# Will this change to a Trainium2 kernel pass its check?

The kernel runs 3 model parts in a row (gemma1b, dsv2, olmo1) on the 8 cores of one Trainium2 chip. It is written with Tile and Bass and kept as a source tree under src/, which a build step joins into one file. The check builds it, runs it in the instruction-level simulator with the race detector on, and compares the outputs with a reference. The source before the change passes.

## The change

~~~diff
--- a/src/common/ffn.py
+++ b/src/common/ffn.py
@@ -33,6 +33,24 @@
         if i + ring >= len(tiles) and (not split or len(tiles) <= ring):
             s.free(dve, counts[-1], bank, *[second] * bool(wide))
     return counts
+def lift_waiting(nc, s, tiles, depth, gate, up, moving, place, columns):
+    for i in tiles:
+        bank, at = place(i)
+        for w, first in ((gate, at), (up, at + columns)):
+            for k in range(depth):
+                last = nc.tensor.matmul(bank[: w(i, k).shape[-1], first : first + columns], w(i, k), moving(k), start=k == 0, stop=k == depth - 1)
+    return s.pe.up(last)
+def leave_waiting(nc, s, groups, columns, act_fn, act, hidden):
+    ring, counts = act.shape[1], []
+    for j, (bank, tiles, rows) in enumerate(groups):
+        n = len(tiles)
+        got = bank[:rows, : 2 * columns * n].rearrange("p (i w c) -> p i w c", i=n, w=2)
+        lit = act[:rows, j % ring, : columns * n].rearrange("p (i c) -> p i c", i=n)
+        if j >= ring:
+            nc.scalar.wait_ge(s.dve.sem, counts[j - ring])
+        nc.vector.wait_ge(s.act.sem, s.act.up(nc.scalar.activation(lit, got[:, :, 0, :], act_fn)))
+        counts.append(s.dve.up(nc.vector.tensor_tensor(hidden(tiles)[:rows], lit, got[:, :, 1, :], ALU.mult)))
+        s.free(s.dve, counts[-1], bank)
 def lower(nc, s, banks, outs, depth, down, hidden, ready, out, columns, view, halves=None, between=None, beside=None, sent=()):
     pe, sc, dve = s.pe, s.act, s.dve
     ring, freed, last_of = len(banks), [], {}
--- a/src/dsv2/keys.py
+++ b/src/dsv2/keys.py
@@ -2,15 +2,15 @@
 from src.dsv2.config import LATENT_TILES as L
 def rotary(env, m):
     nc, c, b = env.nc, env.c, env.banks
-    with env.lanes.section("dsv2.rotary", [m.latall, m.lv, m.kr, m.kt, c.turn32, c.cos2, c.sin2, b[4]]) as s:
+    with env.lanes.section("dsv2.rotary", [m.latall, m.lv, m.kr, m.kt, c.turn32, c.cos2, c.sin2, b[1]]) as s:
         pe, dve, pool = s.pe, s.dve, s.pool
         raw = m.latall[:, :, L, :]
-        swapped = pe.up(nc.tensor.matmul(b[4][:, :256], c.turn32[:, :], raw, start=True, stop=True))
+        swapped = pe.up(nc.tensor.matmul(b[1][:, :256], c.turn32[:, :], raw, start=True, stop=True))
         wide, order = (lambda ap: ap.rearrange("p (c j) -> p c j", c=8)), (lambda ap: ap.rearrange("p (j c) -> p c j", c=8))
         with_cos = pool.up(nc.gpsimd.tensor_tensor(wide(m.kt[:, 0, :]), raw, order(c.cos2[:]), ALU.mult))
         s.free(pool, pool.up(nc.gpsimd.tensor_copy(m.lv[:].rearrange("p k (c j) -> p c k j", c=8), m.latall[:, :, :L, :])), m.lv)
         nc.vector.wait_ge(pe.sem, swapped)
-        t = dve.up(nc.vector.tensor_tensor(wide(m.kt[:, 1, :]), wide(b[4][:, :256]), order(c.sin2[:]), ALU.mult))
+        t = dve.up(nc.vector.tensor_tensor(wide(m.kt[:, 1, :]), wide(b[1][:, :256]), order(c.sin2[:]), ALU.mult))
         nc.vector.wait_ge(dve.sem, t)
         nc.vector.wait_ge(pool.sem, with_cos)
         for h in range(2):
@@ -19,7 +19,7 @@
 def prepare(env, m):
     env.nc.gpsimd.memset(m.kr[:], 0.0)
 def run(env, m):
-    nc, b = env.nc, [env.banks[i] for i in (5, 6, 7, 4)]
+    nc, b = env.nc, [env.banks[i] for i in (2, 4, 5, 6)]
     with env.lanes.section("dsv2.keys", [m.latall, m.lv, m.lift, m.kn, m.v, *b]) as s:
         pe, act = s.pe, s.act
         for h in range(2):
--- a/src/dsv2/queries.py
+++ b/src/dsv2/queries.py
@@ -2,13 +2,14 @@
 from src.common.consts import ACT, ALU
 from src.dsv2.config import GEMMA_TILES as G, SCALE, TILES
 ORDER = (2, 0, 1)
+BANK = {2: 3, 0: 5, 1: 6}
 def products(env, m):
     nc, b = env.nc, env.banks
-    with env.lanes.section("dsv2.queries", [m.yall, m.wq, m.wqr, *b[:3]]) as s:
+    with env.lanes.section("dsv2.queries", [m.yall, m.wq, m.wqr, *(b[i] for i in BANK.values())]) as s:
         for n in ORDER:
             for k in range(G):
                 w = m.wqr[:, k, :] if n == 2 else m.wq[:, k, 192 * n : 192 * n + 128]
-                last = nc.tensor.matmul(b[n][:, :256], w, m.yall[:, :, k, :], start=k == 0, stop=k == G - 1)
+                last = nc.tensor.matmul(b[BANK[n]][:, :256], w, m.yall[:, :, k, :], start=k == 0, stop=k == G - 1)
             s.pe.up(last)
 def squares(env, m):
     with env.lanes.section("dsv2.squares", [m.yall, m.sqall]) as s:
@@ -22,20 +23,20 @@
     return s.pe.up(last)
 def turn(env, m):
     nc, c, b = env.nc, env.c, env.banks
-    uses = [m.q, m.t, m.sqall, m.rsq, c.turn32, c.cos2, c.sin2, c.weights2, c.eps, *b[:4], b[7]]
+    uses = [m.q, m.t, m.sqall, m.rsq, c.turn32, c.cos2, c.sin2, c.weights2, c.eps, b[0], *(b[i] for i in BANK.values()), b[7]]
     with env.lanes.section("dsv2.turn", uses) as s:
         pe, act, dve, pool = s.pe, s.act, s.dve, s.pool
         wide, order = (lambda ap: ap.rearrange("p (c j) -> p c j", c=8)), (lambda ap: ap.rearrange("p (j c) -> p c j", c=8))
-        got = act.up(nc.scalar.activation(m.q[:, 2, :], b[2][:, :256], ACT.Copy, scale=SCALE))
+        got = act.up(nc.scalar.activation(m.q[:, 2, :], b[BANK[2]][:, :256], ACT.Copy, scale=SCALE))
         sums = _roots(env, s, m, b[7])
         nc.tensor.wait_ge(act.sem, got)
-        swapped = pe.up(nc.tensor.matmul(b[3][:, :256], c.turn32[:, :], m.q[:, 2, :], start=True, stop=True))
+        swapped = pe.up(nc.tensor.matmul(b[0][:, :256], c.turn32[:, :], m.q[:, 2, :], start=True, stop=True))
         nc.gpsimd.wait_ge(act.sem, got)
         with_cos = pool.up(nc.gpsimd.tensor_tensor(wide(m.t[:, 0, :]), wide(m.q[:, 2, :]), order(c.cos2[:]), ALU.mult))
         nc.vector.wait_ge(pe.sem, swapped)
-        t = dve.up(nc.vector.tensor_tensor(wide(m.t[:, 1, :]), wide(b[3][:, :256]), order(c.sin2[:]), ALU.mult))
+        t = dve.up(nc.vector.tensor_tensor(wide(m.t[:, 1, :]), wide(b[0][:, :256]), order(c.sin2[:]), ALU.mult))
         for n in (0, 1):
-            act.up(nc.scalar.activation(m.q[:, n, :], b[n][:, :256], ACT.Copy, scale=SCALE))
+            act.up(nc.scalar.activation(m.q[:, n, :], b[BANK[n]][:, :256], ACT.Copy, scale=SCALE))
         root = norms.root(nc, s, m.rsq[:], b[7][:, 0:2], c.eps[:, 4:5], (pe, sums), scale=1.0 / 2048)
         nc.vector.wait_ge(dve.sem, t)
         nc.vector.wait_ge(pool.sem, with_cos)
--- a/src/gemma1b/ffn.py
+++ b/src/gemma1b/ffn.py
@@ -4,12 +4,14 @@
 TILES_ROWS = [(i, rows) for i, (_, rows) in enumerate(HIDDEN_TILES)]
 AT = [at for at, _ in HIDDEN_TILES]
 ROWS = [rows for _, rows in HIDDEN_TILES]
+MORE = 8 * (OWN - FIRST)
+WAIT = {0: (0, 1), 1: (2, 3), 2: (4, 5), 4: (6,)}
+def _weights(m):
+    gate = lambda i, k: m.gate[:, k, AT[i] : AT[i] + ROWS[i]]
+    return gate, lambda i, k: m.up0[:, k, AT[i] : AT[i] + ROWS[i]] if k < LATE else m.up1[:, k - LATE, AT[i] : AT[i] + ROWS[i]]
 def _lift(nc, s, m, banks, tiles, hid, moving, columns, between=None):
     return ffn.lift(
-        nc, s, banks, tiles, TILES,
-        lambda i, k: m.gate[:, k, AT[i] : AT[i] + ROWS[i]],
-        lambda i, k: m.up0[:, k, AT[i] : AT[i] + ROWS[i]] if k < LATE else m.up1[:, k - LATE, AT[i] : AT[i] + ROWS[i]],
-        moving,
+        nc, s, banks, tiles, TILES, *_weights(m), moving,
         ACT.Gelu_apprx_tanh, lambda i: m.act[:, i, :], lambda i: hid[: ROWS[i], i, :], columns, between=between,
     )
 def _lower(nc, s, m, banks, outs, hid, out, ready, columns, halves=None, between=None):
@@ -28,12 +30,17 @@
         ready = _lift(nc, s, m, b[0:3], TILES_ROWS, m.hida, lambda k: m.hall[:, :, k, :], 8 * FIRST, between=lambda i: early(s, i))
         out = ffn.in_halves(SPLIT, m.parta0, m.parta1)
         _lower(nc, s, m, b[3:7], range(TILES), m.hida, out, ready, 8 * FIRST, (SPLIT, m.parta0, m.parta1), lambda i: late(s, i))
-def lift_piece(env, m, first, last, banks=(0, 1, 2)):
-    nc, lanes, b = env.nc, env.lanes, [env.banks[i] for i in banks]
-    with lanes.section("gemma.lift", [m.hallc, m.gate, m.up0, m.up1, m.act, m.hidb, *b[: min(3, last - first)]]) as s:
-        _lift(nc, s, m, b[0:3], TILES_ROWS[first:last], m.hidb, lambda k: m.hallc[:, :, k, :], 8 * (OWN - FIRST))
+def lift_waiting(env, m, *tiles):
+    place = {i: (env.banks[b], 2 * MORE * j) for b, group in WAIT.items() for j, i in enumerate(group)}
+    banks = {id(place[i][0]): place[i][0] for i in tiles}.values()
+    with env.lanes.section("gemma.lift", [m.hallc, m.gate, m.up0, m.up1, *banks]) as s:
+        ffn.lift_waiting(env.nc, s, tiles, TILES, *_weights(m), lambda k: m.hallc[:, :, k, :], place.get, MORE)
+def leave_waiting(env, m):
+    groups = [(env.banks[b], tiles, ROWS[tiles[-1]]) for b, tiles in WAIT.items()]
+    with env.lanes.section("gemma.leave", [m.act, m.hidb, *(bank for bank, _, _ in groups)]) as s:
+        ffn.leave_waiting(env.nc, s, groups, MORE, ACT.Gelu_apprx_tanh, m.act, lambda tiles: m.hidb[:, tiles[0] : tiles[-1] + 1, :])
 def lower_piece(env, m, first, last):
     nc, lanes, b = env.nc, env.lanes, env.banks
     with lanes.section("gemma.lower", [m.hidb, (m.down0, m.down1)[first // SPLIT], (m.down0, m.down1)[(last - 1) // SPLIT], m.partb, *b[3 : 3 + min(3, last - first)]]) as s:
-        _lower(nc, s, m, b[3:6], range(first, last), m.hidb, lambda n: m.partb[:, :, n, :], (), 8 * (OWN - FIRST))
+        _lower(nc, s, m, b[3:6], range(first, last), m.hidb, lambda n: m.partb[:, :, n, :], (), MORE)
 
--- a/src/gemma1b/fold.py
+++ b/src/gemma1b/fold.py
@@ -1,28 +1,25 @@
 from src.common import ffn, norms
 from src.common.consts import ALU, gain
 from src.gemma1b.config import FIRST, OWN, SPLIT, TILES
-def run(env, m, second, out):
-    start(env, m, second)
-    finish(env, m, second, out)
+PARTS = ((0, SPLIT), (SPLIT, TILES))
 def _view(m, second):
     a, z = (FIRST, OWN) if second else (0, FIRST)
     return z - a, m.fsq[:, :, : z - a], m.fold[:, :, : z - a]
-def start(env, m, second):
-    nc, c, bank = env.nc, env.c, env.banks[7]
+def start(env, m, part=None):
+    nc, c, second = env.nc, env.c, part is None
     t, sq, yg = _view(m, second)
-    parts = [(0, TILES, m.sumsb)] if second else [(0, SPLIT, m.sumsa0), (SPLIT, TILES, m.sumsa1)]
-    with env.lanes.section("gemma.fold", [*(sums for _, _, sums in parts), m.fold, m.fsq, c.ident, c.gain, bank]) as s:
+    (a, z), sums, bank = ((0, TILES), m.sumsb, env.banks[7]) if second else (PARTS[part], (m.sumsa0, m.sumsa1)[part], env.banks[7 - part])
+    with env.lanes.section("gemma.fold", [sums, m.fold, m.fsq, c.ident, c.gain, bank]) as s:
         s.warm()
-        for first, last, sums in parts:
-            full = ffn.fold(nc, s.pe, c.ident, bank[:, first * t : last * t], lambda r: sums[:, r, :, :])
-        y = bank[:, : TILES * t].rearrange("p (n t) -> p n t", n=TILES)
+        full = ffn.fold(nc, s.pe, c.ident, bank[:, : (z - a) * t], lambda r: sums[:, r, :, :])
+        y = bank[:, : (z - a) * t].rearrange("p (n t) -> p n t", n=z - a)
         nc.scalar.wait_ge(s.pe.sem, full)
-        got = s.act.up(norms.squares(nc, sq, y))
+        got = s.act.up(norms.squares(nc, sq[:, a:z, :], y))
         s.free(s.act, got, m.fsq)
         nc.vector.wait_ge(s.act.sem, got)
-        s.dve.up(nc.vector.tensor_tensor(yg, y, norms.over_tokens(gain(c, "gemma1b_g_m2"), t), ALU.mult))
+        s.dve.up(nc.vector.tensor_tensor(yg[:, a:z, :], y, norms.over_tokens(gain(c, "gemma1b_g_m2")[:, a:z], t), ALU.mult))
 def finish(env, m, second, out):
-    nc, c, bank = env.nc, env.c, env.banks[6]
+    nc, c, bank = env.nc, env.c, env.banks[6 if second else 5]
     t, sq, yg = _view(m, second)
     x1 = m.x1b if second else m.x1
     with env.lanes.section("gemma.folded", [m.fold, m.fsq, m.rs2, x1, out, c.ones, c.eps, bank]) as s:
--- a/src/schedule.py
+++ b/src/schedule.py
@@ -96,8 +96,14 @@
     d_keys.prepare(env, d)
     tensors, keys = d_layer.fold_kv(env, d)
     more, queries = d_layer.fold_q(env, d)
-    early = lambda s, i: keys(s, range(2 * i - 10, 2 * i - 8)) if i > 4 else None
-    late = lambda s, i: keys(s, [i + 4]) if i < 5 else queries(s, range(FOLDED)) if i == 8 else None
+    early = lambda s, i: keys(s, range(2 * i - 8, 2 * i - 6)) if i > 3 else None
+    def late(s, i):
+        if i < 3:
+            keys(s, [i + 6])
+        elif i == 3:
+            env.nc.scalar.preload_act_table_set(LOG_EXP)
+        else:
+            queries(s, [i - 4])
     g_ffn.first(env, g, (*tensors, *more), early, late)
 def dsv2_attention(env, d, g, o):
     nc, tc, stream = env.nc, env.tc, env.stream
@@ -108,18 +114,22 @@
         stream.sent(env.lanes)
         stream.gate()
         stream.batch(lifts[0])
-        g_ffn.lift_piece(env, g, 0, 4)
-        nc.scalar.preload_act_table_set(LOG_EXP)
-        g_fold.run(env, g, False, d.y0a)
+        g_ffn.lift_waiting(env, g, 0)
+        g_fold.start(env, g, 0)
+        g_ffn.lift_waiting(env, g, 1)
+        g_fold.start(env, g, 1)
+        g_fold.finish(env, g, False, d.y0a)
+        g_ffn.lift_waiting(env, g, 2)
         r.gather(2, d.y0a[:])
         d_latent.run(env, d)
         r.gather(3, d.lat[:])
         stream.sent(env.lanes)
         stream.gate()
         stream.run([load] for load in lifts[1:3])
+        g_ffn.lift_waiting(env, g, 3, 4, 5, 6)
         d_layer.fold_rest(env, d, range(FOLDED, GEMMA_TILES))
         nc.scalar.preload_act_table_set(GELU)
-        g_ffn.lift_piece(env, g, 4, 7, banks=(3, 4, 6))
+        g_ffn.leave_waiting(env, g)
         d_ffn.prepare(env, d.up1)
         d_ffn.prepare_lower(env, d)
         stream.batch(lifts[3])
@@ -157,7 +167,7 @@
     more = o_layer.loads(env, o)
     stream.run((more["k"][:2], more["k"][2:]))
     env.nc.scalar.preload_act_table_set(LOG_EXP)
-    g_fold.start(env, g, True)
+    g_fold.start(env, g)
     d_ffn.pack_more(env, d)
     g_fold.finish(env, g, True, env.c.y0t)
     env.nc.scalar.preload_act_table_set(SILU)
~~~

## Review

The diff moves lift_piece work into waiting PSUM banks and reorders late() calls in src/schedule.py. From the schedule hunks: in which order do the sections run between gemma first and the leave?

~~~text
$ cat -n src/schedule.py | sed -n '75,154p'
75	        g_scores.run(env, g)
76	        setup.load_rest(nc, env.ins, env.c, t)
77	        g_mix.run(env, g)
78	        r.scatter(1, g.yhead0[:])
79	        r.scatter(2, g.yhead1[:])
80	        stream.sent(env.lanes)
81	        stream.gate()
82	        stream.batch(lifts[2])
83	        g_attn_out.run(env, g)
84	        r.gather(3, g.h2[:])
85	        stream.sent(env.lanes, [g.pause])
86	        r.gather(4, g.h2c[:])
87	        ffn.warm(env, env.banks[7], g.gate, 5)
88	        setup.fill_rest(nc, env.lanes, env.arena, env.c, t)
89	def gemma_ffn(env, g, d):
90	    stream = env.stream
91	    stream.gate()
92	    down0, down1 = g_layer.lower_loads(env, g)
93	    more = d_layer.attention_loads(env, d)
94	    stream.run(([more["w_kv"]], down0, down1, [more["w_q"]], [more["w_lift"]], more["w_o"]))
95	    d_ffn.prepare(env, d.gate0, d.gate1, d.up0)
96	    d_keys.prepare(env, d)
97	    tensors, keys = d_layer.fold_kv(env, d)
98	    more, queries = d_layer.fold_q(env, d)
99	    early = lambda s, i: keys(s, range(2 * i - 10, 2 * i - 8)) if i > 4 else None
100	    late = lambda s, i: keys(s, [i + 4]) if i < 5 else queries(s, range(FOLDED)) if i == 8 else None
101	    g_ffn.first(env, g, (*tensors, *more), early, late)
102	def dsv2_attention(env, d, g, o):
103	    nc, tc, stream = env.nc, env.tc, env.stream
104	    lifts = d_layer.lift_loads(env, d)
105	    with Round(tc, [g.sumsa0[:], g.sumsa1[:], d.yall[:], d.latall[:]]) as r:
106	        r.scatter(0, g.parta0[:])
107	        r.scatter(1, g.parta1[:])
108	        stream.sent(env.lanes)
109	        stream.gate()
110	        stream.batch(lifts[0])
111	        g_ffn.lift_piece(env, g, 0, 4)
112	        nc.scalar.preload_act_table_set(LOG_EXP)
113	        g_fold.run(env, g, False, d.y0a)
114	        r.gather(2, d.y0a[:])
115	        d_latent.run(env, d)
116	        r.gather(3, d.lat[:])
117	        stream.sent(env.lanes)
118	        stream.gate()
119	        stream.run([load] for load in lifts[1:3])
120	        d_layer.fold_rest(env, d, range(FOLDED, GEMMA_TILES))
121	        nc.scalar.preload_act_table_set(GELU)
122	        g_ffn.lift_piece(env, g, 4, 7, banks=(3, 4, 6))
123	        d_ffn.prepare(env, d.up1)
124	        d_ffn.prepare_lower(env, d)
125	        stream.batch(lifts[3])
126	        nc.scalar.preload_act_table_set(LOG_EXP)
127	        d_queries.squares(env, d)
128	        d_queries.products(env, d)
129	        d_queries.turn(env, d)
130	        d_keys.rotary(env, d)
131	        d_keys.run(env, d)
132	    env.nc.gpsimd.tensor_copy(env.c.y0t[:, :, :OWN], d.y0a[:])
133	    d_scores.run(env, d)
134	def dsv2_out(env, d, g, o):
135	    stream = env.stream
136	    with Round(env.tc, [d.sumsx[:], d.sums0[:], d.sums1[:], d.hall2a[:], d.hall2b[:], g.sumsb[:]]) as r:
137	        d_mix.start(env, d)
138	        r.scatter(0, d.partx[:])
139	        d_mix.products(env, d, 0)
140	        r.scatter(1, d.part0[:])
141	        d_mix.products(env, d, 1)
142	        r.scatter(2, d.part1[:])
143	        g_ffn.lower_piece(env, g, 0, 4)
144	        d_attn_out.run(env, d, False)
145	        r.gather(3, d.h2a[:])
146	        g_ffn.lower_piece(env, g, 4, 9)
147	        r.scatter(5, g.partb[:])
148	        d_attn_out.run(env, d, True)
149	        r.gather(4, d.h2b[:])
150	        stream.sent(env.lanes, [g.pause])
151	        env.nc.scalar.preload_act_table_set(SILU)
152	        d_ffn.lift(env, d)
153	def dsv2_ffn(env, d, g, o):
154	    stream = env.stream
~~~

The order runs from the first gemma FFN through latent, fold_rest and the leave, with queries, rotary and keys after it; users of banks between them are not shown. From d_layer.fold_kv, fold_q and fold_rest at lines 97, 98 and 120: which tiles do the keys and queries callbacks touch, and with which engine and counts?

~~~text
$ cat -n src/dsv2/layer.py | sed -n '1,70p'
1	from src.common.consts import ACT, ALU, gain
2	from src.common.stream import pieces
3	from src.dsv2.config import GEMMA_TILES as G, TILES
4	def rows(env, name):
5	    return env.ins["dsv2_" + name].rearrange("(k p) n -> p k n", p=128)
6	def attention_loads(env, m):
7	    loads = {name: (w, rows(env, name)) for w, name in ((m.wkv, "w_kv"), (m.wq, "w_q"), (m.lift, "w_lift"))}
8	    loads["w_o"] = pieces(m.wo, rows(env, "w_o"), (1,))
9	    return loads
10	def _fold(nc, s, m, c, w, k, freed, parts):
11	    g = lambda k: gain(c, "dsv2_g_a")[:, k : k + 1]
12	    if k + G < TILES:
13	        term = m.wtmp[:, k % 2, : w.shape[2]]
14	        if k - 2 in freed:
15	            nc.scalar.wait_ge(s.dve.sem, freed[k - 2])
16	        nc.vector.wait_ge(s.act.sem, s.act.up(nc.scalar.activation(term, w[:, k + G, :], ACT.Copy, scale=g(k + G))))
17	    for to, columns in parts:
18	        if k + G < TILES:
19	            ins = nc.vector.scalar_tensor_tensor(to, columns(w[:, k, :]), g(k), columns(term), ALU.mult, ALU.add)
20	        else:
21	            ins = nc.vector.tensor_scalar(to, columns(w[:, k, :]), g(k), None, ALU.mult)
22	        freed[k] = s.dve.up(ins)
23	def fold_kv(env, m):
24	    freed = {}
25	    def work(s, tiles):
26	        for k in tiles:
27	            rotary = m.wkr[:, k, :].rearrange("p (r e) -> p r e", r=2), lambda ap: ap[:, 512:576].unsqueeze(1).to_broadcast([128, 2, 64])
28	            _fold(env.nc, s, m, env.c, m.wkv, k, freed, [(m.wkv[:, k, :512], lambda ap: ap[:, :512]), rotary])
29	    return (m.wkv, m.wkr, m.wtmp, env.c.gain), work
30	def fold_q(env, m):
31	    freed = {}
32	    heads = lambda ap: ap.rearrange("p (h e) -> p h e", h=2)
33	    def work(s, tiles):
34	        for k in tiles:
35	            rotary = heads(m.wqr[:, k, :]), lambda ap: heads(ap)[:, :, 128:192]
36	            _fold(env.nc, s, m, env.c, m.wq, k, freed, [(heads(m.wq[:, k, :])[:, :, :128], lambda ap: heads(ap)[:, :, :128]), rotary])
37	    return (m.wq, m.wqr, m.wtmp, env.c.gain), work
38	def fold_rest(env, m, tiles):
39	    tensors, work = fold_q(env, m)
40	    with env.lanes.section("dsv2.fold_q", tensors) as s:
41	        work(s, tiles)
42	def lift_loads(env, m):
43	    out = []
44	    for name, tensors in (("w_gate", (m.gate0, m.gate1)), ("w_up", (m.up0, m.up1))):
45	        for i, t in enumerate(tensors):
46	            out.append((t, rows(env, name)[:, 8 * i : 8 * i + 8, :], t[:, : 8 * 684].rearrange("p (k n) -> p k n", k=8)))
47	    return out
48	def lower_loads(env, m):
49	    out = []
50	    for i, t in enumerate((m.down0, m.down1)):
51	        down = env.ins["dsv2_w_down"][:, 1024 * i : 1024 * i + 1024]
52	        out.append([(t, down[:640, :].rearrange("(k p) n -> p k n", p=128), t[:, :5, :]), (t, down[640:, :], t[:44, 5, :])])
53	    return out
~~~

The helper ffn.lift_waiting and the callbacks early and late are named in the diff. Where does src/common/ffn.py call between, and what do lift and lower wait for?

~~~text
$ cat -n src/common/ffn.py | sed -n '1,80p'
1	from src.common.consts import ALU
2	def lift(nc, s, banks, tiles, depth, gate, up, moving, act_fn, act, hidden, columns, split=0, between=None):
3	    pe, sc, dve = s.pe, s.act, s.dve
4	    ring, counts, fulls = 3 if split else len(banks), [], {}
5	    def products(bank, at, w, m, ks):
6	        for k in ks:
7	            last = nc.tensor.matmul(bank[: w(m, k).shape[-1], at : at + columns], w(m, k), moving(k), start=k == 0, stop=k == depth - 1)
8	        return last
9	    if split:
10	        for ks in (range(split), range(split, depth)):
11	            for i, (m, _) in enumerate(tiles[:ring]):
12	                products(banks[2 * i], 0, gate, m, ks)
13	                last = products(banks[2 * i + 1], 0, up, m, ks)
14	                if ks[-1] == depth - 1:
15	                    fulls[i] = pe.up(last)
16	    for i, (m, rows) in enumerate(tiles):
17	        wide = split and i < ring
18	        bank, second = (banks[2 * i], banks[2 * i + 1]) if wide else (banks[i % ring],) * 2
19	        at = 0 if wide else 256
20	        if not wide:
21	            if i >= ring:
22	                nc.tensor.wait_ge(dve.sem, counts[i - ring])
23	            products(bank, 0, gate, m, range(depth))
24	            fulls[i] = pe.up(products(bank, 256, up, m, range(depth)))
25	        if between:
26	            between(i)
27	        nc.scalar.wait_ge(pe.sem, fulls[i])
28	        if i >= ring:
29	            nc.scalar.wait_ge(dve.sem, counts[i - ring])
30	        lit = sc.up(nc.scalar.activation(act(i % ring)[:rows, :columns], bank[:rows, :columns], act_fn))
31	        nc.vector.wait_ge(sc.sem, lit)
32	        counts.append(dve.up(nc.vector.tensor_tensor(hidden(m), act(i % ring)[:rows, :columns], second[:rows, at : at + columns], ALU.mult)))
33	        if i + ring >= len(tiles) and (not split or len(tiles) <= ring):
34	            s.free(dve, counts[-1], bank, *[second] * bool(wide))
35	    return counts
36	def lower(nc, s, banks, outs, depth, down, hidden, ready, out, columns, view, halves=None, between=None, beside=None, sent=()):
37	    pe, sc, dve = s.pe, s.act, s.dve
38	    ring, freed, last_of = len(banks), [], {}
39	    def product(i, n, k):
40	        last = nc.tensor.matmul(banks[i % ring][:, :columns], down(n, k), hidden(k), start=k == 0, stop=k == depth - 1)
41	        full = pe.up(last) if k == depth - 1 else None
42	        if beside:
43	            next(beside, None)
44	        return full
45	    early = outs[: ring - 1] if ready else ()
46	    for i, n in enumerate(early):
47	        for k in range(depth - 1):
48	            if i == 0:
49	                nc.tensor.wait_ge(dve.sem, ready[min(max(k, 2), depth - 2)])
50	            product(i, n, k)
51	    for i, n in enumerate(outs):
52	        if i >= ring:
53	            line, count = freed[i - ring]
54	            nc.tensor.wait_ge(line.sem, count)
55	        if i == 0 and ready:
56	            nc.tensor.wait_ge(dve.sem, ready[depth - 1])
57	        for k in range(depth - 1 if i < len(early) else 0, depth):
58	            full = product(i, n, k)
59	        bank = banks[i % ring]
60	        if i % 2:
61	            nc.vector.wait_ge(pe.sem, full)
62	            freed.append((dve, dve.up(nc.vector.tensor_copy(out(n), view(bank[:, :columns])))))
63	        else:
64	            nc.scalar.wait_ge(pe.sem, full)
65	            freed.append((sc, sc.up(nc.scalar.copy(out(n), view(bank[:, :columns])))))
66	        last_of[freed[-1][0]] = freed[-1][1]
67	        if halves and n in (halves[0] - 1, outs[-1]):
68	            for line, count in last_of.items():
69	                s.free(line, count, halves[1] if n < halves[0] else halves[2])
70	        elif sent and n == outs[-1]:
71	            for line, count in last_of.items():
72	                s.free(line, count, sent)
73	        if between:
74	            between(i)
75	    for _ in beside or ():
76	        pass
77	    if halves or sent:
78	        for line in last_of:
79	            s.tick(line)
80	def warm(env, bank, weights, count):
~~~

layer.py lines 13 to 16 show the scalar engine writing wtmp slot k % 2 with a wait kept only per closure, and freed is separate for fold_kv and fold_q; ffn.py lines 73 to 74 run late after each copy. How does g_ffn.first pass banks, ready and between, and does anything between key and query folds order the shared wtmp?

~~~text
$ cat -n src/gemma1b/ffn.py | sed -n '1,40p'
1	from src.common import ffn
2	from src.common.consts import ACT
3	from src.gemma1b.config import FIRST, HIDDEN_TILES, LATE, OWN, SPLIT, TILES
4	TILES_ROWS = [(i, rows) for i, (_, rows) in enumerate(HIDDEN_TILES)]
5	AT = [at for at, _ in HIDDEN_TILES]
6	ROWS = [rows for _, rows in HIDDEN_TILES]
7	def _lift(nc, s, m, banks, tiles, hid, moving, columns, between=None):
8	    return ffn.lift(
9	        nc, s, banks, tiles, TILES,
10	        lambda i, k: m.gate[:, k, AT[i] : AT[i] + ROWS[i]],
11	        lambda i, k: m.up0[:, k, AT[i] : AT[i] + ROWS[i]] if k < LATE else m.up1[:, k - LATE, AT[i] : AT[i] + ROWS[i]],
12	        moving,
13	        ACT.Gelu_apprx_tanh, lambda i: m.act[:, i, :], lambda i: hid[: ROWS[i], i, :], columns, between=between,
14	    )
15	def _lower(nc, s, m, banks, outs, hid, out, ready, columns, halves=None, between=None):
16	    down = lambda n, k: m.down0[: ROWS[k], k, 128 * n : 128 * n + 128] if n < SPLIT else m.down1[: ROWS[k], k, 128 * (n - SPLIT) : 128 * (n - SPLIT) + 128]
17	    ffn.lower(
18	        nc, s, banks, outs, len(ROWS), down,
19	        lambda k: hid[: ROWS[k], k, :], ready,
20	        out, columns, lambda bank: bank.rearrange("p (c t) -> p c t", c=8), halves, between,
21	    )
22	def first(env, m, more, early, late):
23	    nc, b = env.nc, env.banks
24	    uses = [m.hall, m.gate, m.up0, m.up1, m.down0, m.down1, m.act, m.hida, m.parta0, m.parta1, *b[:7]]
25	    uses += {id(t): t for t in more}.values()
26	    with env.lanes.section("gemma.ffn", uses) as s:
27	        s.warm()
28	        ready = _lift(nc, s, m, b[0:3], TILES_ROWS, m.hida, lambda k: m.hall[:, :, k, :], 8 * FIRST, between=lambda i: early(s, i))
29	        out = ffn.in_halves(SPLIT, m.parta0, m.parta1)
30	        _lower(nc, s, m, b[3:7], range(TILES), m.hida, out, ready, 8 * FIRST, (SPLIT, m.parta0, m.parta1), lambda i: late(s, i))
31	def lift_piece(env, m, first, last, banks=(0, 1, 2)):
32	    nc, lanes, b = env.nc, env.lanes, [env.banks[i] for i in banks]
33	    with lanes.section("gemma.lift", [m.hallc, m.gate, m.up0, m.up1, m.act, m.hidb, *b[: min(3, last - first)]]) as s:
34	        _lift(nc, s, m, b[0:3], TILES_ROWS[first:last], m.hidb, lambda k: m.hallc[:, :, k, :], 8 * (OWN - FIRST))
35	def lower_piece(env, m, first, last):
36	    nc, lanes, b = env.nc, env.lanes, env.banks
37	    with lanes.section("gemma.lower", [m.hidb, (m.down0, m.down1)[first // SPLIT], (m.down0, m.down1)[(last - 1) // SPLIT], m.partb, *b[3 : 3 + min(3, last - first)]]) as s:
38	        _lower(nc, s, m, b[3:6], range(first, last), m.hidb, lambda n: m.partb[:, :, n, :], (), 8 * (OWN - FIRST))
~~~

The slots and the split of the folds depend on constants named in the diff and in layer.py. What values do GEMMA_TILES, TILES, FOLDED, SPLIT, FIRST, OWN and HIDDEN_TILES have?

~~~text
$ grep -rnE '(^|[ ,])(GEMMA_TILES|TILES|FOLDED|SPLIT|FIRST|OWN|HIDDEN_TILES|LATE|LATENT_TILES)\b.* = |wtmp' src
src/olmo1/config.py:1:WIDTH, TILES, OWN, SEQS = 2048, 16, 6, 48
src/gemma1b/config.py:1:TOKENS, WIDTH, TILES = 384, 1152, 9
src/gemma1b/config.py:3:OWN = 48
src/gemma1b/config.py:4:SPLIT = 5
src/gemma1b/config.py:5:FIRST = 32
src/gemma1b/config.py:7:LATE = 4
src/gemma1b/config.py:9:HIDDEN_TILES = [(m * 128, min(128, HIDDEN - m * 128)) for m in range(7)]
src/dsv2/config.py:1:WIDTH, TILES, OWN = 2048, 16, 32
src/dsv2/config.py:2:SPLIT = 8
src/dsv2/config.py:3:FOLDED = 5
src/dsv2/config.py:4:GEMMA_TILES = 9
src/dsv2/config.py:6:LATENT_TILES = 4
src/dsv2/config.py:9:FIRST = 6
src/dsv2/layer.py:13:        term = m.wtmp[:, k % 2, : w.shape[2]]
src/dsv2/layer.py:29:    return (m.wkv, m.wkr, m.wtmp, env.c.gain), work
src/dsv2/layer.py:37:    return (m.wq, m.wqr, m.wtmp, env.c.gain), work
src/dsv2/plan.py:15:    "wtmp": (A + 39712, [128, 2, 576], F32),
~~~

Sections and s.free decide cross-section orders for the waiting banks and the first fold section. Where are section, free, tick, warm and up defined in the source?

~~~text
$ grep -rnE 'def (section|free|tick|warm|up|sent|__enter__|__exit__)\b|class ' src
src/common/arena.py:5:class Arena:
src/common/stream.py:1:class Stream:
src/common/stream.py:7:    def sent(self, lanes, pause=()):
src/common/order.py:2:class Engine:
src/common/order.py:29:class Engines:
src/common/order.py:36:class Line:
src/common/order.py:49:    def up(self, ins):
src/common/order.py:57:class Section:
src/common/order.py:62:    def __enter__(self):
src/common/order.py:68:    def free(self, line, count, *tensors):
src/common/order.py:71:    def warm(self):
src/common/order.py:73:    def tick(self, line):
src/common/order.py:84:    def __exit__(self, *exc):
src/common/order.py:100:class Lanes:
src/common/order.py:105:    def section(self, name, uses):
src/common/env.py:5:class Env:
src/common/ffn.py:80:def warm(env, bank, weights, count):
src/common/exchange.py:4:class Round:
src/common/exchange.py:7:    def __enter__(self):
src/common/exchange.py:11:    def __exit__(self, *exc):
src/build.py:43:class Module:
src/build.py:112:            self.edit(n.lineno, line.index(n.name.encode(), line.index(b"class " if isinstance(n, ast.ClassDef) else b"def ", n.col_offset) + 4), n.name, self.prefix + n.name)
~~~

wtmp is one fp32 tile with two slots, and 16 TILES with GEMMA_TILES 9 give key tiles 0 to 6 a term; the waits seen so far in ffn.py stand between lines 22 and 31 and between lines 49 and 64. Does order.py add waits inside a section, at up or at free, that could order key tile 6 before query tile 0?

~~~text
$ cat -n src/common/order.py | sed -n '1,80p'
1	ENGINES = {"pe": "tensor", "act": "scalar", "dve": "vector", "pool": "gpsimd"}
2	class Engine:
3	    def __init__(self, engines, line, engine):
4	        self.engines, self.line, self.engine, self.waits = engines, line, engine, []
5	    def wait_ge(self, sem, count):
6	        if self.engines.section:
7	            self.waits.append((sem, count))
8	            self.engines.section.lines[self.line].learn(sem, count)
9	        else:
10	            self.engine.wait_ge(sem, count)
11	    def flush(self):
12	        for sem, count in self.waits:
13	            self.engine.wait_ge(sem, count)
14	        self.waits = []
15	    def __getattr__(self, name):
16	        op = getattr(self.engine, name)
17	        section = self.engines.section
18	        if not section or not callable(op):
19	            return op
20	        def call(*args, **kwargs):
21	            first, self.waits = self.waits[:1], self.waits[1:]
22	            self.flush()
23	            ins = op(*args, **kwargs)
24	            for sem, count in first:
25	                ins.wait_op(sem, count, "sem-ge")
26	            section.lines[self.line].touch(ins, [*args, *kwargs.values()])
27	            return ins
28	        return call if name not in ("lower_ap", "preload_act_table_set") else op
29	class Engines:
30	    def __init__(self, nc):
31	        self.nc, self.section = nc, None
32	        for line, name in ENGINES.items():
33	            setattr(self, name, Engine(self, line, getattr(nc, name)))
34	    def __getattr__(self, name):
35	        return getattr(self.nc, name)
36	class Line:
37	    def __init__(self, section, sem):
38	        self.section, self.sem, self.n = section, sem, 0
39	        self.order, self.open, self.last = {}, [], {}
40	        self.known, self.marks = {}, [{}]
41	    def learn(self, sem, count):
42	        for line in self.section.lines.values():
43	            if line.sem is sem:
44	                seen = {**(line.marks[count] if count <= line.n else {}), line: count}
45	                self.known |= {other: max(n, self.known.get(other, 0)) for other, n in seen.items()}
46	    def touch(self, ins, operands):
47	        self.order[ins.ins.name] = at = len(self.order)
48	        self.open += [(at, x.tensor.name) for x in operands if hasattr(x, "tensor")]
49	    def up(self, ins):
50	        ins.then_inc(self.sem, 1)
51	        self.n += 1
52	        at = self.order.get(ins.ins.name, -1)
53	        self.last |= {name: self.n for i, name in self.open if i <= at}
54	        self.open = [(i, name) for i, name in self.open if i > at]
55	        self.marks.append({**self.known, self: self.n})
56	        return self.n
57	class Section:
58	    def __init__(self, tc, engines, name, sems, uses):
59	        self.tc, self.engines, self.name, self.uses, self.done = tc, engines, name, list(uses), {}
60	        self.lines = {e: Line(self, sems[e]) for e in ENGINES}
61	        self.early = set()
62	    def __enter__(self):
63	        self.pe, self.act, self.dve, self.pool = self.lines.values()
64	        self.ctx = self.tc.tile_critical(name=self.name, done=self.done)
65	        self.ctx.__enter__()
66	        self.engines.section = self
67	        return self
68	    def free(self, line, count, *tensors):
69	        self.done.setdefault((line.sem, count), []).extend(t[:] for t in tensors)
70	        self.early |= {id(t) for t in tensors}
71	    def warm(self):
72	        self.pool.up(self.tc.nc.gpsimd.nop())
73	    def tick(self, line):
74	        engine = getattr(self.engines, next(ENGINES[e] for e in ENGINES if self.lines[e] is line))
75	        engine.wait_ge(line.sem, line.n)
76	        line.up(engine.nop())
77	    def _users(self, name):
78	        users = [(line, line.last[name]) for line in self.lines.values() if name in line.last]
79	        users = users or [(line, line.n) for line in self.lines.values() if line.n]
80	        for line, n in users:
~~~

Of the new waiting banks, 0 and 1 stay occupied across d_latent.run, called at line 115 of schedule.py before the change; 2 and 4 are filled after it. Which banks and which engine order does the latent section use?

~~~text
$ cat -n src/dsv2/latent.py | sed -n '1,60p'
1	from src.common import norms
2	from src.common.consts import ACT, ALU, gain
3	from src.dsv2.config import GEMMA_TILES as G, LATENT_TILES as L, OWN, TILES
4	SHARE = 512 * 1e-6 / 2048
5	def run(env, m):
6	    nc, lanes, c, b = env.nc, env.lanes, env.c, env.banks
7	    uses = [m.y0a, m.sq, m.rs, m.wkv, m.wkr, m.lat, m.latg, m.lsq, m.lrs, c.ones, c.gain, c.eps, b[5], b[6], b[7]]
8	    with lanes.section("dsv2.latent", uses) as s:
9	        s.warm()
10	        pe, act, dve = s.pe, s.act, s.dve
11	        squared = act.up(norms.squares(nc, m.sq[:], m.y0a[:]))
12	        for n in range(L + 1):
13	            for k in range(G):
14	                w = m.wkv[:, k, 128 * n : 128 * n + 128] if n < L else m.wkr[:, k, :]
15	                last = nc.tensor.matmul(b[5][:, OWN * n : OWN * n + OWN], w, m.y0a[:, k, :], start=k == 0, stop=k == G - 1)
16	        down = pe.up(last)
17	        nc.tensor.wait_ge(act.sem, squared)
18	        of_x = pe.up(norms.total(nc, c.ones, b[7][:, :OWN], lambda k: m.sq[:, k % G, :], TILES))
19	        y = b[5][:, : L * OWN].rearrange("p (n t) -> p n t", n=L)
20	        nc.scalar.wait_ge(pe.sem, down)
21	        sq = act.up(norms.squares(nc, m.lsq[:], y))
22	        nc.tensor.wait_ge(act.sem, sq)
23	        total = pe.up(norms.total(nc, c.ones, b[6][:, :OWN], lambda k: m.lsq[:, k, :], L))
24	        nc.vector.wait_ge(pe.sem, of_x)
25	        share = dve.up(nc.vector.tensor_scalar(m.lrs[:], b[7][:, :OWN], SHARE, None, ALU.mult))
26	        nc.vector.wait_ge(pe.sem, total)
27	        nc.vector.wait_ge(dve.sem, share)
28	        both = dve.up(nc.vector.tensor_tensor(m.lrs[:], m.lrs[:], b[6][:, :OWN], ALU.add))
29	        nc.vector.wait_ge(act.sem, sq)
30	        lg = dve.up(nc.vector.tensor_tensor(m.latg[:], y, norms.over_tokens(gain(c, "dsv2_g_c"), OWN), ALU.mult))
31	        root = norms.root(nc, s, m.lrs[:], m.lrs[:], c.eps[:, 3:4], (dve, both))
32	        first = norms.root(nc, s, m.rs[:], b[7][:, :OWN], c.eps[:, 4:5], (dve, share), scale=1.0 / 2048)
33	        nc.vector.wait_ge(act.sem, root)
34	        nc.vector.wait_ge(dve.sem, lg)
35	        dve.up(nc.vector.tensor_tensor(m.lat[:, :L, :], m.latg[:], norms.over_tiles(m.lrs[:], L), ALU.mult))
36	        nc.vector.wait_ge(act.sem, first)
37	        s.free(dve, dve.up(nc.vector.tensor_tensor(m.lat[:, L, :], b[5][:, L * OWN : L * OWN + OWN], m.rs[:], ALU.mult)), m.lat)
38	        s.tick(dve)
~~~

The race detector decides whether an overwrite of wtmp without a wait is reported. Where do the pages describe how it orders two engines?

~~~text
$ grep -rnE '[Rr]ace.?detect|happens.before|vector clock' docs
(library or docs, not printed)
~~~

plan.py line 15 puts wtmp at A + 39712. Where does it put the other dsv2 tiles, the query and key tiles that the changed order touches among them?

~~~text
$ cat -n src/dsv2/plan.py | sed -n '1,60p'
1	from src.common.arena import BF16, CONST, F32, WEIGHT as W, WORK as A
2	TABLE = {
3	    "wkv": (W + 69312, [128, 16, 576], BF16),
4	    "wq": (W + 87744, [128, 16, 384], BF16),
5	    "wqr": (W + 100032, [128, 9, 128], BF16),
6	    "lift": (W + 104128, [128, 4, 512], BF16),
7	    "wo": (W + 108224, [128, 2, 2048], BF16),
8	    "gate0": (W + 116480, [128, 5568], BF16),
9	    "gate1": (W + 127616, [128, 5568], BF16),
10	    "up0": (W, [128, 5568], BF16),
11	    "up1": (W + 11136, [128, 5568], BF16),
12	    "down0": (W + 22272, [128, 6, 1024], BF16),
13	    "down1": (W + 34560, [128, 6, 1024], BF16),
14	    "wkr": (A + 25152, [128, 9, 128], BF16),
15	    "wtmp": (A + 39712, [128, 2, 576], F32),
16	    "y0a": (CONST + 5536, [128, 9, 32], BF16),
17	    "yall": (W + 138752, [128, 8, 9, 32], BF16),
18	    "sqall": (W + 143360, [128, 9, 256], BF16),
19	    "rsq": (A + 53952, [128, 2], F32),
20	    "xga": (A + 13280, [128, 16, 6], F32),
21	    "xgb": (A + 13664, [128, 16, 26], F32),
22	    "sq": (A + 15328, [128, 9, 32], BF16),
23	    "sqa": (A + 15328, [128, 16, 6], BF16),
24	    "sqb": (A + 15520, [128, 16, 26], BF16),
25	    "lv": (A + 13280, [128, 4, 256], BF16),
26	    "rs": (A + 17376, [128, 32], F32),
27	    "lat": (A + 17504, [128, 5, 32], BF16),
28	    "latg": (A + 17824, [128, 4, 32], F32),
29	    "lsq": (A + 18336, [128, 4, 32], BF16),
30	    "lrs": (A + 18592, [128, 32], F32),
31	    "mixa": (A + 18720, [128, 2, 48], BF16),
32	    "mixb": (A + 18912, [128, 2, 208], BF16),
33	    "latall": (A + 29920, [128, 8, 5, 32], BF16),
34	    "q": (A + 32480, [128, 3, 256], BF16),
35	    "kn": (A + 34016, [128, 2, 256], BF16),
36	    "kr": (A + 16352, [128, 2, 256], BF16),
37	    "v": (A + 36064, [128, 2, 256], BF16),
38	    "t": (A + 47008, [128, 2, 256], F32),
39	    "kt": (A + 20736, [128, 2, 256], F32),
40	    "sm": (W + 146944, [128, 4, 256], F32),
41	    "st": (A + 53888, [128, 16], F32),
42	    "p": (W + 138752, [128, 4, 256], BF16),
43	    "pt": (W + 144896, [128, 2, 2, 256], BF16),
44	    "partx": (A + 37088, [128, 8, 16, 6], BF16),
45	    "part0": (A + 38624, [128, 8, 8, 26], BF16),
46	    "part1": (A + 41952, [128, 8, 8, 26], BF16),
47	    "sumsx": (A + 22848, [128, 8, 16, 6], BF16),
48	    "sums0": (A + 24384, [128, 8, 8, 26], BF16),
49	    "sums1": (A + 27712, [128, 8, 8, 26], BF16),
50	    "x1": (A + 32480, [128, 16, 32], F32),
51	    "h2a": (A + 16352, [128, 16, 6], BF16),
52	    "h2b": (A + 16544, [128, 16, 26], BF16),
53	    "hall2a": (A + 3328, [128, 8, 16, 6], BF16),
54	    "hall2b": (A + 4864, [128, 8, 16, 26], BF16),
55	    "ha": (A + 17504, [128, 16, 48], BF16),
56	    "hb0": (A + 37088, [128, 8, 208], BF16),
57	    "hb1": (A + 40416, [128, 8, 208], BF16),
58	    "act": (A + 34560, [128, 3, 208], F32),
59	    "hida": (A + 19744, [128, 6, 48], BF16),
60	    "hidb": (A, [128, 6, 208], BF16),
~~~

order.py adds no wait in up, touch or free; within ffn.lower a tick comes only after the loop, and latent uses banks 5 to 7, which misses the waiting banks. The docs hits left the detector's rule for SBUF open. From the leave hunk: do act, hidb, fold and the fold operands have sizes that fit 256 columns, and where do they lie?

~~~text
$ grep -rnE '"(act|hida|hidb|fold|fsq|hallc|gate|up0|up1|down0|down1|sumsa0|sumsa1|parta0|parta1|rs2)":' src/gemma1b
src/gemma1b/plan.py:8:    "gate": (W + 22080, [128, 9, 864], BF16),
src/gemma1b/plan.py:9:    "up0": (W + 37632, [128, 4, 864], BF16),
src/gemma1b/plan.py:10:    "up1": (W + 44544, [128, 5, 864], BF16),
src/gemma1b/plan.py:11:    "down0": (W + 53184, [128, 7, 640], BF16),
src/gemma1b/plan.py:12:    "down1": (W + 62144, [128, 7, 512], BF16),
src/gemma1b/plan.py:32:    "rs2": (A + 19072, [128, 48], F32),
src/gemma1b/plan.py:52:    "hallc": (A + 37408, [128, 8, 9, 16], BF16),
src/gemma1b/plan.py:53:    "act": (A, [128, 3, 256], F32),
src/gemma1b/plan.py:54:    "hida": (A + 3072, [128, 7, 256], BF16),
src/gemma1b/plan.py:55:    "hidb": (A + 52096, [128, 7, 128], BF16),
src/gemma1b/plan.py:56:    "parta0": (A + 6912, [128, 8, 5, 32], BF16),
src/gemma1b/plan.py:57:    "parta1": (A + 9472, [128, 8, 4, 32], BF16),
src/gemma1b/plan.py:59:    "sumsa0": (A + 20544, [128, 8, 5, 32], BF16),
src/gemma1b/plan.py:60:    "sumsa1": (A + 23104, [128, 8, 4, 32], BF16),
src/gemma1b/plan.py:62:    "fold": (A + 11520, [128, 9, 32], F32),
src/gemma1b/plan.py:63:    "fsq": (A + 12672, [128, 9, 32], BF16),
~~~

Where does the library define the race detector's report for an unordered pair in SBUF?

~~~text
$ grep -rnE '[Rr]ace.?[Dd]etect|RaceCondition|vector.clock|happens.before' lib/concourse
(library or docs, not printed)
~~~

The plan gives act three slots of 256 columns, enough for two tiles of 8 * (48 - 32) = 128; fold ends at 11520 + 1152 = 12672, where fsq begins. The library hits named a detector with clocks but did not show its SBUF rule. Open is the simulator's answer to the wtmp slot 0 overwrite: does the check report it?

## Verdict

1. Key folds now end at late(2), and query tile 0 moves from late(8) to late(4). fold_kv and fold_q share wtmp, slot k % 2, but each has its own freed dictionary (layer.py 13-16, 24, 31).
2. Key tile 6 has a term, since 6 + 9 < 16. It is folded at late(0): the vector engine reads slot 0 there. Query 0 writes slot 0 from the scalar engine at late(4).
3. Before: key 6 ran at late(2), ahead of the vector copy of i=3. The tensor engine waited for that copy before i=7 (ffn.py 52-54), and the scalar engine waited for i=8 before the query. That ordered the pair.
4. Now the last wait that ffn.lower gives the scalar engine before the query is full(4). Ahead of it the tensor engine waited for freed[0], a scalar copy, and for ready[6], a vector count raised before late(0). The vector copy of i=1 is waited for at i=5 only. The pair is unordered. order.py 49-72 adds no wait; tick, which waits at line 75, comes after the loop.
5. Query 1 uses slot 1; key 5 precedes ready[6], so it is ordered. FOLDED is 5, so queries 0-4 are complete.
6. Waiting banks 0, 1, 2, 4: latent uses 5-7, fold 7, 6 and 5; two tiles need 512 columns. No conflict was found there. Stream loads and exchanges were not read and remain open, with less weight.
7. Step 4 weighs most: a data race on wtmp.

Forecast: data race.

## The check

~~~text
tile_stack_gemma1b_dsv2_olmo1.py: 48 modules, 2023 lines
E   concourse.bass_interp.WorkerRaceCondition: Worker process crashed during simulation: 1 (exit code 1), 2 (exit code 1), 3 (exit code 1), 4 (exit code 1), 5 (exit code 1), 6 (exit code 1), 7 (exit code 1), 8 (exit code 1)
E   Worker 1 raised bass_rust.RaceCondition: Single-core race (core 0)
E   WRITE(timed_kernel/dsv2_wtmp_185) without proper synchronization with prior op READ(timed_kernel/dsv2_wtmp_185) which is DVE instruction #104, but this WRITE is only synchronized with DVE instructions through #103.
E   Prior Instruction I-1108 : DVE TensorScalarPtr wait:S[lane_act1]>=25 out=[dt.bfloat16@timed_kernel/dsv2_wkv_173_set+3456:[[9216, 128], [1, 512]]] in=[dt.bfloat16@timed_kernel/dsv2_wkv_173_set+3456:[[9216, 128], [1, 512]], dt.float32@timed_kernel/const_gain_99_set+46:[[94, 128], [1, 1]], dt.float32@timed_kernel/dsv2_wtmp_185_set:[[1152, 128], [1, 512]]] op0=AluOpType.mult reverse0=False op1=AluOpType.add reverse1=False apply_transpose=False is_tensor_scalar_addr=False is_scalar_tensor_tensor=True is_tensor_tensor_scan=False negate_second_output=False  update:S[lane_dve1]++1 layer=timed_kernel
E   Current Instruction I-1135 : ACT Activation wait:S[stream1]>=80 out=[dt.float32@timed_kernel/dsv2_wtmp_185_set:[[1152, 128], [1, 384]]] in=[dt.bfloat16@timed_kernel/dsv2_wq_174_set+3456:[[6144, 128], [1, 384]], 0, dt.float32@timed_kernel/const_gain_99_set+49:[[94, 128], [1, 1]], 0] func=ActivationFunctionType.Copy  update:S[lane_act1]++1 layer=timed_kernel
E   Prior READ AP: PhysicalAccessPattern(ap=[[1152, 128], [1, 512]], offset=0, dtype=dt.float32, dynamic_ap_info=None, memref='timed_kernel/dsv2_wtmp_185', memsetref='timed_kernel/dsv2_wtmp_185_set', shape_register=None, bass_ap=None)
E   Current WRITE AP: PhysicalAccessPattern(ap=[[1152, 128], [1, 384]], offset=0, dtype=dt.float32, dynamic_ap_info=None, memref='timed_kernel/dsv2_wtmp_185', memsetref='timed_kernel/dsv2_wtmp_185_set', shape_register=None, bass_ap=None)
E   Shadow view of prior READ:700
E   Shadow view of current WRITE:845
E   Prior Instruction Traceback:
E     File "test_sim_stack_gemma1b_dsv2_olmo1.py", line 1161, in test_tile_stack_gemma1b_dsv2_olmo1
E       _rtest()
E     File "test_sim_stack_gemma1b_dsv2_olmo1.py", line 867, in test_tile_stack_gemma1b_dsv2_olmo1
E       _ret = tile_stack_gemma1b_dsv2_olmo1_kernel(tc, ins, outs)
E     File "src/main.py:17, in tile_stack_gemma1b_dsv2_olmo1_kernel
E       schedule__run(tc, {name: ap for name, ap in ins.items()}, outs, stack)
E     File "src/schedule.py:45, in schedule__run
E       schedule__gemma_ffn(env, g, d)
E     File "src/schedule.py:107, in schedule__gemma_ffn
E       gemma1b_ffn__first(env, g, (*tensors, *more), early, late)
E     File "src/gemma1b/ffn.py:32, in gemma1b_ffn__first
E       gemma1b_ffn___lower(nc, s, m, b[3:7], range(gemma1b_config__TILES), m.hida, out, ready, 8 * gemma1b_config__FIRST, (gemma1b_config__SPLIT, m.parta0, m.parta1), lambda i: late(s, i))
E     File "src/gemma1b/ffn.py:19, in gemma1b_ffn___lower
E       common_ffn__lower(
E     File "src/common/ffn.py:92, in common_ffn__lower
E       between(i)
E     File "src/gemma1b/ffn.py:32, in <lambda>
E       gemma1b_ffn___lower(nc, s, m, b[3:7], range(gemma1b_config__TILES), m.hida, out, ready, 8 * gemma1b_config__FIRST, (gemma1b_config__SPLIT, m.parta0, m.parta1), lambda i: late(s, i))
E     File "src/schedule.py:102, in late
E       keys(s, [i + 6])
E     File "src/dsv2/layer.py:28, in work
E       dsv2_layer___fold(env.nc, s, m, env.c, m.wkv, k, freed, [(m.wkv[:, k, :512], lambda ap: ap[:, :512]), rotary])
E     File "src/dsv2/layer.py:19, in dsv2_layer___fold
E       ins = nc.vector.scalar_tensor_tensor(to, columns(w[:, k, :]), g(k), columns(term), common_consts__ALU.mult, common_consts__ALU.add)
E     File "src/common/order.py:23, in call
E       ins = op(*args, **kwargs)
E   Current Instruction Traceback:
E     File "test_sim_stack_gemma1b_dsv2_olmo1.py", line 1161, in test_tile_stack_gemma1b_dsv2_olmo1
E       _rtest()
E     File "test_sim_stack_gemma1b_dsv2_olmo1.py", line 867, in test_tile_stack_gemma1b_dsv2_olmo1
...
E     File "src/common/order.py:23, in call
E       ins = op(*args, **kwargs)
E   caused by RuntimeError: in instruction I-1135: OpDebugInfo(OpDebugInfoData { op_name: None, tensorizer_id: None, filename: Some("tile_stack_gemma1b_dsv2_olmo1.py"), lineno: Some(87), bass_funcname: Some("common_order__Engine.__getattr__.<locals>.call"), kernel_name: Some("test_tile_stack_gemma1b_dsv2_olmo1:timed_kernel"), 
E   (The other workers' errors are in this exception's `raised`, and on stderr.)
1 failed
~~~

## Finding the cause

The run answered the open question: the detector reports the scalar write of wtmp slot 0 (gain column 49) against vector read #104 from late at i + 6, with order only through #103. Shared bookkeeping of the slots needs the callers. Who calls fold_kv, fold_q, fold_rest and _fold, and on which lines?

~~~text
$ grep -rnE 'fold_kv|fold_q|fold_rest|_fold\(|freed' src
src/olmo1/cache.py:9:        freed = []
src/olmo1/cache.py:13:                line, count = freed[g - len(b)]
src/olmo1/cache.py:22:                freed.append((dve, dve.up(nc.vector.tensor_copy(dst, got))))
src/olmo1/cache.py:25:                freed.append((act, act.up(nc.scalar.copy(dst, got))))
src/schedule.py:97:    tensors, keys = d_layer.fold_kv(env, d)
src/schedule.py:98:    more, queries = d_layer.fold_q(env, d)
src/schedule.py:130:        d_layer.fold_rest(env, d, range(FOLDED, GEMMA_TILES))
src/common/ffn.py:56:    ring, freed, last_of = len(banks), [], {}
src/common/ffn.py:71:            line, count = freed[i - ring]
src/common/ffn.py:80:            freed.append((dve, dve.up(nc.vector.tensor_copy(out(n), view(bank[:, :columns])))))
src/common/ffn.py:83:            freed.append((sc, sc.up(nc.scalar.copy(out(n), view(bank[:, :columns])))))
src/common/ffn.py:84:        last_of[freed[-1][0]] = freed[-1][1]
src/dsv2/layer.py:10:def _fold(nc, s, m, c, w, k, freed, parts):
src/dsv2/layer.py:14:        if k - 2 in freed:
src/dsv2/layer.py:15:            nc.scalar.wait_ge(s.dve.sem, freed[k - 2])
src/dsv2/layer.py:22:        freed[k] = s.dve.up(ins)
src/dsv2/layer.py:23:def fold_kv(env, m):
src/dsv2/layer.py:24:    freed = {}
src/dsv2/layer.py:28:            _fold(env.nc, s, m, env.c, m.wkv, k, freed, [(m.wkv[:, k, :512], lambda ap: ap[:, :512]), rotary])
src/dsv2/layer.py:30:def fold_q(env, m):
src/dsv2/layer.py:31:    freed = {}
src/dsv2/layer.py:36:            _fold(env.nc, s, m, env.c, m.wq, k, freed, [(heads(m.wq[:, k, :])[:, :, :128], lambda ap: heads(ap)[:, :, :128]), rotary])
src/dsv2/layer.py:38:def fold_rest(env, m, tiles):
src/dsv2/layer.py:39:    tensors, work = fold_q(env, m)
src/dsv2/layer.py:40:    with env.lanes.section("dsv2.fold_q", tensors) as s:
~~~

The grep gave two callers in src/schedule.py lines 97 and 98, and fold_rest at layer.py line 39, which runs in a section of its own. The patch gives the key and query folds of the first section one record of the last vector read per wtmp slot. Does the check pass once query tile 0 waits for key tile 6?

The message names a scalar write of dsv2_wtmp slot 0 for the wq fold with gain column 49, ordered with vector instructions only through #103, against vector read #104: the first part of key tile 6, issued by keys(s, [i + 6]) at i = 0. The change moved query tile 0 from late(8) to late(4). By then the scalar engine has only learned, through the tensor engine, of vector work up to ready[6], which precedes late(0). layer.py picks slot k % 2 but keeps a separate freed dictionary in fold_kv and in fold_q, and it looks up k - 2, which is -2 for query tile 0: the tile finds no entry and gets no wait for a vector count from the record. The old position was covered by the vector copy of i = 3, which the tensor engine awaited before i = 7.

~~~diff
--- a/src/dsv2/layer.py
+++ b/src/dsv2/layer.py
@@ -11,24 +11,24 @@
     g = lambda k: gain(c, "dsv2_g_a")[:, k : k + 1]
     if k + G < TILES:
         term = m.wtmp[:, k % 2, : w.shape[2]]
-        if k - 2 in freed:
-            nc.scalar.wait_ge(s.dve.sem, freed[k - 2])
+        if k % 2 in freed:
+            nc.scalar.wait_ge(s.dve.sem, freed[k % 2])
         nc.vector.wait_ge(s.act.sem, s.act.up(nc.scalar.activation(term, w[:, k + G, :], ACT.Copy, scale=g(k + G))))
     for to, columns in parts:
         if k + G < TILES:
             ins = nc.vector.scalar_tensor_tensor(to, columns(w[:, k, :]), g(k), columns(term), ALU.mult, ALU.add)
         else:
             ins = nc.vector.tensor_scalar(to, columns(w[:, k, :]), g(k), None, ALU.mult)
-        freed[k] = s.dve.up(ins)
-def fold_kv(env, m):
-    freed = {}
+        count = s.dve.up(ins)
+        if k + G < TILES:
+            freed[k % 2] = count
+def fold_kv(env, m, freed):
     def work(s, tiles):
         for k in tiles:
             rotary = m.wkr[:, k, :].rearrange("p (r e) -> p r e", r=2), lambda ap: ap[:, 512:576].unsqueeze(1).to_broadcast([128, 2, 64])
             _fold(env.nc, s, m, env.c, m.wkv, k, freed, [(m.wkv[:, k, :512], lambda ap: ap[:, :512]), rotary])
     return (m.wkv, m.wkr, m.wtmp, env.c.gain), work
-def fold_q(env, m):
-    freed = {}
+def fold_q(env, m, freed):
     heads = lambda ap: ap.rearrange("p (h e) -> p h e", h=2)
     def work(s, tiles):
         for k in tiles:
@@ -36,7 +36,7 @@
             _fold(env.nc, s, m, env.c, m.wq, k, freed, [(heads(m.wq[:, k, :])[:, :, :128], lambda ap: heads(ap)[:, :, :128]), rotary])
     return (m.wq, m.wqr, m.wtmp, env.c.gain), work
 def fold_rest(env, m, tiles):
-    tensors, work = fold_q(env, m)
+    tensors, work = fold_q(env, m, {})
     with env.lanes.section("dsv2.fold_q", tensors) as s:
         work(s, tiles)
 def lift_loads(env, m):
--- a/src/schedule.py
+++ b/src/schedule.py
@@ -94,8 +94,9 @@
     stream.run(([more["w_kv"]], down0, down1, [more["w_q"]], [more["w_lift"]], more["w_o"]))
     d_ffn.prepare(env, d.gate0, d.gate1, d.up0)
     d_keys.prepare(env, d)
-    tensors, keys = d_layer.fold_kv(env, d)
-    more, queries = d_layer.fold_q(env, d)
+    freed = {}
+    tensors, keys = d_layer.fold_kv(env, d, freed)
+    more, queries = d_layer.fold_q(env, d, freed)
     early = lambda s, i: keys(s, range(2 * i - 8, 2 * i - 6)) if i > 3 else None
     def late(s, i):
         if i < 3:
~~~

The race on wtmp should be gone, because query tile 0 waits for the second vector part of key tile 6 and query tile 1 for key tile 5. Those reads stand earlier in program order, so no deadlock arises from the waits. The check likely passes; the stream and exchange orders were not read.

~~~text
tile_stack_gemma1b_dsv2_olmo1.py: 48 modules, 2024 lines
Relative error of output 0 in the simulator: 5.159e-03
Relative error of output 1 in the simulator: 6.776e-03
Relative error of output 2 in the simulator: 7.658e-03
1 passed
~~~

The fix was run again with one part left out at a time (lines of the changed kernel):
- src/dsv2/layer.py:14: needed; without it: E   concourse.bass_interp.WorkerRaceCondition: Worker process crashed during simulation: 1 (exit code 1), 2 (exit code 1), 4 (exit code 1), 5 (exit code 1), 6 (exit code 1), 8 (exit code 1)
- src/dsv2/layer.py:22: needed; without it: E   TypeError: dsv2_layer__fold_kv() takes 2 positional arguments but 3 were given
- src/dsv2/layer.py:30: needed; without it: E   TypeError: dsv2_layer__fold_q() takes 2 positional arguments but 3 were given
- src/dsv2/layer.py:39: needed; without it: E   TypeError: dsv2_layer__fold_q() missing 1 required positional argument: 'freed'
- src/schedule.py:97: needed; without it: E   TypeError: dsv2_layer__fold_kv() missing 1 required positional argument: 'freed'

## Why

In src/dsv2/layer.py the scalar engine writes slot k % 2 of wtmp and the vector engine reads it. fold_kv and fold_q kept separate freed dictionaries, looked up by k - 2, so query tile 0 had no wait for key tile 6, the previous user of slot 0. The change put them at late(4) and late(0); full(4) covered vector work only up to ready[6]. The RaceCondition named a wtmp write ordered through #103 against read #104. With one dictionary keyed by slot the check passed; without the part at line 14 a race came back, its tile not printed.

Where two folds shared the slots of wtmp, separate records gave no order from the last key read to the first query write: other waits supplied it before the change, and the shared record did in the version that passed.

Read before the verdict: src/schedule.py:75-154, src/dsv2/layer.py:1-70, src/common/ffn.py:1-80, src/gemma1b/ffn.py:1-40, src/common/order.py:1-80, src/dsv2/latent.py:1-60, src/dsv2/plan.py:1-60.
